# Will this change to a Trainium2 kernel pass its check?

The kernel runs 3 model parts in a row (bertl, mixerl, mpt1b) on the 8 cores of one Trainium2 chip. It is written with Tile and Bass and kept as a source tree under src/, which a build step joins into one file. The check builds it, runs it in the instruction-level simulator with the race detector on, and compares the outputs with a reference. The source before the change passes.

## The change

~~~diff
--- a/src/bertl/attention.py
+++ b/src/bertl/attention.py
@@ -32,10 +32,12 @@
     run(inproj.queries_keys(k, 1, 320, dve=True))
     while k.rows_due:
         scores.rows(k)
-    other = scores.both(k, 1, ((0, 1), (1, 4)), banks=(6, 7, 2, 3))
+    k.max_banks = (6, 7, 2, 3)
+    other = scores.both(k, 1, ((0, 1), (1, 4)))
     weave(inproj.values(k, 0), other)
     scores.rows(k)
     weave(inproj.values(k, 1), other)
+    k.max_banks = (6, 7)
     return other
 def attention(k):
     a = k.a
--- a/src/bertl/scores.py
+++ b/src/bertl/scores.py
@@ -1,12 +1,12 @@
 from src.bertl.inproj import turn
 from src.common.ctx import ALU, AX
-def maxima(k, b, i0, n, banks):
+def maxima(k, b, i0, n):
     nc, a, s = k.nc, k.a, k.s
     tiles = slice(5 * b + i0, 5 * b + i0 + n)
     keys = b * 640
     for i in range(n + 1):
         for h in range(2):
-            c = banks[(2 * i + h) % len(banks)]
+            c = k.max_banks[(2 * i + h) % len(k.max_banks)]
             bank = a.bank(c)
             s.pe.wait(k.free[c], k.qk_ready[b, h])
             for t in range(n) if i == n else (i,):
@@ -41,7 +41,7 @@
     k.free[i] = line.mark(copy(out=a["q1"][0:2, cols], in_=a.bank(i)[0:2, : n * 128]))
     for t in range(5 * b + i0, 5 * b + i0 + n):
         k.row_ready[t] = k.free[i]
-def both(k, b, parts, banks=(6, 7)):
+def both(k, b, parts):
     for i0, n in parts:
-        yield from maxima(k, b, i0, n, banks)
+        yield from maxima(k, b, i0, n)
 
--- a/src/common/ctx.py
+++ b/src/common/ctx.py
@@ -14,4 +14,5 @@
         self.p_free = [None] * 4
         self.xt_ready, self.qk_ready, self.v_ready, self.row_ready, self.rows_due = {}, {}, {}, {}, []
         self.summed = self.rec_free = None
+        self.max_banks = (6, 7)
 
~~~

## Review

The diff moves the bank list of maxima from an argument bound at the generator's creation to the attribute k.max_banks, read at every step. The first hunk lies in src/bertl/attention.py. Which code creates, weaves and resumes the generator other, and what runs after k.max_banks returns to (6, 7)?

~~~text
$ cat -n src/bertl/attention.py | sed -n '1,75p'
1	from itertools import chain
2	from src.bertl import inproj, probs, scores
3	from src.common.order import run, weave
4	from src.common.section import Section
5	def columns(k):
6	    nc, a, s = k.nc, k.a, k.s
7	    out = a.bank(7)[:, :22]
8	    s.dve.wait(s.pe.mark(nc.tensor.matmul(out, lhsT=a["vecs0"][:], rhs=a["ident"][:22, :22], start=True, stop=True)))
9	    k.free[7] = s.dve.mark(nc.vector.tensor_copy(out=a["cols0"][:], in_=out))
10	    s.act.wait(k.free[7])
11	    s.dve.wait(k.free[7])
12	def idle(k, n):
13	    a = k.a
14	    for _ in range(n):
15	        rhs = a["ones"][:].unsqueeze(1).broadcast_to([128, 4, 128])
16	        k.nc.tensor.matmul(a.bank(6).rearrange("p (a b) -> p a b", a=4), lhsT=a["ones"][:], rhs=rhs, start=True, stop=True)
17	def project(k):
18	    flips = lambda tiles, dve: chain(*(inproj.flip_tile(k, j, dve) for j in tiles))
19	    for j in range(5):
20	        run(inproj.flip_tile(k, j))
21	        idle(k, 2 if j < 3 else 0)
22	    columns(k)
23	    run(inproj.queries_keys(k, 0, 0, dve=True))
24	    run(flips((5,), True))
25	    run(inproj.queries_keys(k, 0, 320, dve=True))
26	    other = scores.both(k, 0, ((0, 4), (4, 1)))
27	    weave(flips((6, 7, 8, 9), False), other)
28	    scores.rows(k) if k.rows_due else None
29	    weave(inproj.queries_keys(k, 1, 0), other)
30	    run(other)
31	    scores.rows(k)
32	    run(inproj.queries_keys(k, 1, 320, dve=True))
33	    while k.rows_due:
34	        scores.rows(k)
35	    other = scores.both(k, 1, ((0, 1), (1, 4)), banks=(6, 7, 2, 3))
36	    weave(inproj.values(k, 0), other)
37	    scores.rows(k)
38	    weave(inproj.values(k, 1), other)
39	    return other
40	def attention(k):
41	    a = k.a
42	    with Section(k, "attention") as s:
43	        steps = probs.pipeline(k, project(k))
44	        while next(steps) < 2:
45	            pass
46	        s.ends(s.dve.last(), a["mixA"])
47	        run(steps)
48	        names = [f"x{j}" for j in range(10)] + [f"p{i}" for i in range(4)]
49	        names += ["xT0", "xT1", "ident", "wq", "wk", "wv", "vecs0", "cols0", "q0", "q1", "k0", "k1", "v", "bv", "nm", "part", "neg", "ls", "rec"]
50	        for line in (s.pe, s.act, s.dve):
51	            s.ends(line.last(), *(a[n] for n in names))
52	        for bank in range(0, 8, 2):
53	            s.ends(k.free[bank], a.pairs[bank // 2])
54	            s.ends(k.free[bank + 1], a.pairs[bank // 2])
55	        s.ends(s.dve.last(), a["mixB"], a["ones"])
~~~

Lines 35 to 39 create other, weave it with two values generators and return it; lines 43 to 47 hand it to probs.pipeline. The diff resets k.max_banks before that return, so any leftover steps would see (6, 7). In scores.py, the file of the second hunk, where does maxima yield, mark k.free and use each bank's content?

~~~text
$ cat -n src/bertl/scores.py | sed -n '1,50p'
1	from src.bertl.inproj import turn
2	from src.common.ctx import ALU, AX
3	def maxima(k, b, i0, n, banks):
4	    nc, a, s = k.nc, k.a, k.s
5	    tiles = slice(5 * b + i0, 5 * b + i0 + n)
6	    keys = b * 640
7	    for i in range(n + 1):
8	        for h in range(2):
9	            c = banks[(2 * i + h) % len(banks)]
10	            bank = a.bank(c)
11	            s.pe.wait(k.free[c], k.qk_ready[b, h])
12	            for t in range(n) if i == n else (i,):
13	                lhsT = a[f"q{h}"][:, (5 * b + i0 + t) * 128 : (5 * b + i0 + t + 1) * 128]
14	                kh = a[f"k{h}"]
15	                out, rhs = (bank, kh[:, keys : keys + 512]) if i < n else (bank[:, t * 128 : (t + 1) * 128], kh[:, keys + 512 : keys + 640])
16	                mm = nc.tensor.matmul(out, lhsT=lhsT, rhs=rhs, start=True, stop=True)
17	            s.dve.wait(s.pe.mark(mm))
18	            if i < n:
19	                out, src = a["part"][:, 5 * b + i0 + i, 1 - h, 0:1], bank
20	            else:
21	                out, src = a["part"][:, tiles, 1 - h, 1], bank[:, : n * 128].rearrange("p (t r) -> p t r", t=n)
22	            k.free[c] = last = s.dve.mark(nc.vector.tensor_reduce(out=out, in_=src, axis=AX.X, op=ALU.max))
23	            yield
24	    s.dve.wait(last)
25	    neg, cols = a["neg"][:, tiles], a["nm"][:, tiles, :].rearrange("p t (h z) -> p t h z", h=2)
26	    high, low = cols[:, :, :, 0], cols[:, :, :, 1]
27	    s.dve.wait(s.dve.mark(nc.vector.tensor_reduce(out=neg, in_=a["part"][:, tiles], axis=AX.X, op=ALU.max, negate=True)))
28	    s.dve.wait(s.dve.mark(nc.vector.tensor_copy(out=high, in_=neg)))
29	    k.rows_due.append((b, i0, n, s.dve.mark(nc.vector.tensor_tensor(out=low, in0=neg, in1=high, op=ALU.subtract))))
30	def rows(k, bank=None):
31	    nc, a, s = k.nc, k.a, k.s
32	    b, i0, n, neg = k.rows_due.pop(0)
33	    i = bank or turn(k)
34	    s.pe.wait(k.free[i], neg)
35	    for t in range(n):
36	        mm = nc.tensor.matmul(a.bank(i)[:, t * 128 : (t + 1) * 128], lhsT=a["nm"][:, 5 * b + i0 + t, :], rhs=a["ident"][:], start=True, stop=True)
37	    line, copy = (s.dve, nc.vector.tensor_copy) if bank else (s.act, nc.scalar.copy)
38	    line.wait(s.pe.mark(mm))
39	    cols = slice((5 * b + i0) * 128, (5 * b + i0 + n) * 128)
40	    copy(out=a["q0"][64:66, cols], in_=a.bank(i)[64:66, : n * 128])
41	    k.free[i] = line.mark(copy(out=a["q1"][0:2, cols], in_=a.bank(i)[0:2, : n * 128]))
42	    for t in range(5 * b + i0, 5 * b + i0 + n):
43	        k.row_ready[t] = k.free[i]
44	def both(k, b, parts, banks=(6, 7)):
45	    for i0, n in parts:
46	        yield from maxima(k, b, i0, n, banks)
~~~

Line 9 picks the bank, line 11 waits on k.free of that bank and line 22 replaces the mark, with a yield at line 23 after each step; the tail at lines 24 to 29 appends rows_due. The leftover steps go to probs.pipeline, named at line 43 of attention.py. Where does probs.py resume the generator, and which banks does it use meanwhile?

~~~text
$ cat -n src/bertl/probs.py | sed -n '1,75p'
1	from src.bertl.scores import rows
2	from src.common.ctx import ACT, ALU
3	from src.common.order import run
4	LAG = 2
5	CHUNKS = ((0, 0, 3, "A", 0, 1), (0, 3, 2, "A", 3, 1), (1, 0, 1, "A", 5, 0), (1, 1, 4, "B", 0, 0))
6	def score(k, c, r):
7	    nc, a, s = k.nc, k.a, k.s
8	    b, t0, n = CHUNKS[c][:3]
9	    w = n * 128
10	    cols = slice((5 * b + t0) * 128, (5 * b + t0 + n) * 128)
11	    keys = slice((5 * b + r) * 128, (5 * b + r + 1) * 128)
12	    i = k.pair_turn = (k.pair_turn + 1) % 2
13	    slot = k.p_turn = (k.p_turn + 1) % 4
14	    s.pe.wait(k.free[2 * i], k.free[2 * i + 1], *(k.row_ready[5 * b + t] for t in range(t0, t0 + n)))
15	    for h in range(2):
16	        mm = nc.tensor.matmul(a.pairs[i][:, h, :w], lhsT=a[f"k{h}"][:, keys], rhs=a[f"q{h}"][:, cols], start=True, stop=True)
17	    s.act.wait(s.pe.mark(mm), k.p_free[slot])
18	    e = s.act.mark(nc.scalar.activation(out=a[f"p{slot}"][:, :, :w], in_=a.pairs[i][:, :, :w], func=ACT.Exp, scale=0.125))
19	    k.free[2 * i] = k.free[2 * i + 1] = e
20	    return e, slot
21	def add(k, c, r, e, slot):
22	    nc, a, s = k.nc, k.a, k.s
23	    b, _, n = CHUNKS[c][:3]
24	    w, bank = n * 128, 4 + 2 * (c % 2)
25	    s.pe.wait(e, k.free[bank], k.free[bank + 1], k.v_ready[b])
26	    for h in range(2):
27	        lhsT = a["v"][:, 5 * b + r, 128 * h : 128 * h + 128]
28	        mm = nc.tensor.matmul(a.bank(bank + h)[:, :w], lhsT=lhsT, rhs=a[f"p{slot}"][:, h, :w], start=r == 0, stop=r == 4)
29	    k.p_free[slot] = k.summed = s.pe.mark(mm)
30	def divide(k, c):
31	    nc, a, s = k.nc, k.a, k.s
32	    _, _, n, group, m0, _ = CHUNKS[c]
33	    w, bank = n * 128, 4 + 2 * (c % 2)
34	    b0, b1, ls, rec = a.bank(bank)[:, :w], a.bank(bank + 1)[:, :w], a["ls"][:, :w], a["rec"][:, :w]
35	    if c == 1:
36	        s.dve.wait(k.summed, k.rec_free)
37	        nc.vector.reciprocal(out=rec[0:64], in_=b0[64:128])
38	        e = s.dve.mark(nc.vector.reciprocal(out=rec[64:128], in_=b1[0:64]))
39	    else:
40	        s.act.wait(k.summed, k.rec_free)
41	        nc.scalar.activation(out=ls[0:64], in_=b0[64:128], func=ACT.Ln)
42	        s.act.wait(s.act.mark(nc.scalar.activation(out=ls[64:128], in_=b1[0:64], func=ACT.Ln)))
43	        e = s.act.mark(nc.scalar.activation(out=rec, in_=ls, func=ACT.Exp, scale=-1.0))
44	    view = "p (j s q) -> p j s q"
45	    out = a["mix" + group][:].rearrange("p s (j q) -> p j s q", q=16)[:, m0 : m0 + n]
46	    s.dve.wait(e)
47	    for h, src in enumerate((b0, b1)):
48	        hp = slice(64 * h, 64 * h + 64)
49	        i0, i1 = (x[hp].rearrange(view, s=8, q=16) for x in (src, rec))
50	        k.free[bank + h] = k.rec_free = s.dve.mark(nc.vector.tensor_tensor(out=out[hp], in0=i0, in1=i1, op=ALU.mult))
51	def pipeline(k, maxima):
52	    steps = [(c, r) for c in range(len(CHUNKS)) for r in range(5)]
53	    made, due, done = [], {}, -1
54	    for i in range(len(steps) + LAG):
55	        if i < len(steps):
56	            made.append(score(k, *steps[i]))
57	        if i < 3:
58	            run(maxima, 2 if i < 2 else None)
59	        if i >= LAG:
60	            c, r = steps[i - LAG]
61	            add(k, c, r, *made[i - LAG])
62	            if r == 4:
63	                due[i + CHUNKS[c][5]] = c
64	        if i == 3:
65	            rows(k, bank=6)
66	        if i in due:
67	            done = due[i]
68	            divide(k, done)
69	        yield done
~~~

Lines 36 and 38 of attention.py advance other by weave, imported from src.common.order at line 3, and the count of steps taken before line 39 decides how many remain after the reset. How does weave interleave its two generators, and when does it stop?

~~~text
$ cat -n src/common/order.py | sed -n '1,40p'
1	_END = object()
2	def run(steps, n=None):
3	    while n is None or n > 0:
4	        if next(steps, _END) is _END:
5	            return
6	        if n is not None:
7	            n -= 1
8	def weave(steps, other, ratio=1):
9	    while next(steps, _END) is not _END:
10	        run(other, ratio)
~~~

In order.py weave takes one step of other per yield of the first generator. In probs.py lines 57 and 58 resume the leftover two steps at a time, then to the end at i == 2; score waits on the k.free of its pair. How many yields has inproj.values, named at line 36 of attention.py, and which banks do it and turn use?

~~~text
$ cat -n src/bertl/inproj.py | sed -n '1,75p'
1	from src.bertl.config import COL
2	from src.common.ctx import ACT, ALU
3	def flip_tile(k, j, dve=True):
4	    nc, a, s = k.nc, k.a, k.s
5	    x, out = a[f"x{j}"], a[f"xT{j // 5}"]
6	    c = slice(j % 5 * 128, (j % 5 + 1) * 128)
7	    k.xt_ready[j] = []
8	    for half in range(2):
9	        i = 2 * (j % 2) + half
10	        bank = a.bank(i)
11	        s.pe.wait(k.free[i])
12	        for n in range(4):
13	            f = 4 * half + n
14	            mm = nc.tensor.matmul(bank[:, n * 128 : (n + 1) * 128], lhsT=x[:, f::8], rhs=a["ident"][:], start=True, stop=True)
15	        full = s.pe.mark(mm)
16	        src, dst = bank.rearrange("p (n t) -> p n t", n=4), out[:, 4 * half : 4 * half + 4, c]
17	        if half and dve:
18	            s.dve.wait(full)
19	            k.free[i] = s.dve.mark(nc.vector.tensor_copy(out=dst, in_=src))
20	        else:
21	            s.act.wait(full)
22	            k.free[i] = s.act.mark(nc.scalar.copy(out=dst, in_=src))
23	        k.xt_ready[j].append(k.free[i])
24	        yield
25	def turn(k):
26	    k.turns += 1
27	    return 4 + k.turns % 2
28	def queries_keys(k, b, c0, dve=False):
29	    nc, a, s = k.nc, k.a, k.s
30	    cols = slice(b * 640 + c0, b * 640 + c0 + 320)
31	    for w, bias, out in (("wq", "b_q", "q"), ("wk", "b_k", "k")):
32	        i = turn(k)
33	        bank = a.bank(i)[:, :320]
34	        s.pe.wait(k.free[i], *(m for j in range(5 if c0 else 3) for m in k.xt_ready[5 * b + j]))
35	        for n in range(8):
36	            mm = nc.tensor.matmul(bank, lhsT=a[w][:, n, :], rhs=a[f"xT{b}"][:, n, c0 : c0 + 320], start=n == 0, stop=n == 7)
37	            if n in (2, 5):
38	                yield
39	        full = s.pe.mark(mm)
40	        for h in range(2):
41	            hp = slice(64 * h, 64 * h + 64)
42	            col = a["cols0"][hp, COL[bias] : COL[bias] + 1]
43	            line = s.dve if h and dve else s.act
44	            line.wait(full)
45	            if h and dve:
46	                inst = nc.vector.tensor_scalar(out=a[out + "1"][hp, cols], in0=bank[hp], scalar1=col, scalar2=None, op0=ALU.add)
47	            else:
48	                inst = nc.scalar.activation(out=a[f"{out}{h}"][hp, cols], in_=bank[hp], func=ACT.Identity, bias=col)
49	            k.qk_ready[b, h] = line.mark(inst)
50	        k.free[i] = [k.qk_ready[b, 0], k.qk_ready[b, 1]]
51	        yield
52	def values(k, b):
53	    nc, a, s = k.nc, k.a, k.s
54	    for t0, n in ((0, 4), (4, 1)):
55	        i = turn(k)
56	        bank = a.bank(i)
57	        s.pe.wait(k.free[i], *(m for j in range(5) for m in k.xt_ready[5 * b + j]))
58	        for t in range(n):
59	            for f in range(8):
60	                lhsT = a[f"xT{b}"][:, f, (t0 + t) * 128 : (t0 + t + 1) * 128]
61	                out = bank[:, t * 128 : (t + 1) * 128]
62	                nc.tensor.matmul(out, lhsT=lhsT, rhs=a["wv"][:, f, :], start=f == 0, stop=False)
63	            mm = nc.tensor.matmul(out, lhsT=a["ones"][:], rhs=a["bv"][:], start=False, stop=True)
64	            if t < n - 1:
65	                yield
66	        s.act.wait(s.pe.mark(mm))
67	        src = bank[:, : n * 128].rearrange("p (t h e) -> p t h e", t=n, h=2)
68	        dst = a["v"][:, 5 * b + t0 : 5 * b + t0 + n, :].rearrange("p t (x e) -> p t x e", x=4)[:, :, 0:4:3, :]
69	        k.free[i] = s.act.mark(nc.scalar.copy(out=dst, in_=src))
70	        k.v_ready[b] = k.free[i]
71	        yield
~~~

k.free, k.pair_turn and k.max_banks live on the context object. Where over the whole of src are the line class, its wait and mark, the bank and pair views and the initial k.free and turns defined?

~~~text
$ grep -rnE 'max_banks|pair_turn|k\.turn|self\.(free|turn)|def (wait|mark|last|bank|ends|both|maxima)\b|pairs\b|^class ' src
src/mpt1b/norm.py:16:            bank = a.pairs[2][:, half, :256]
src/mpt1b/norm.py:26:            s.ends(e, a["pnT"], a.pairs[2])
src/mpt1b/finish.py:10:                c, bank = slice(512 * n, 512 * n + 512), a.pairs[2][:16, n, :]
src/mpt1b/finish.py:16:        s.ends(e, a["odd"], a.pairs[2])
src/mpt1b/finish.py:27:        s.ends(e, a[f"y2_{i}"], a["odd"], a.pairs[2 + i % 4 // 2])
src/bertl/secondnorm.py:10:            bank = a.pairs[SUMS][:rows, n, :]
src/bertl/secondnorm.py:15:        s.ends(m, a.pairs[SUMS], a["sel" + g], *(a[f"rp{j}"] for j in js))
src/bertl/secondnorm.py:25:            m = s.dve.mark(nc.vector.tensor_tensor(out=x, in0=a.pairs[SUMS][:rows, n, :], in1=x, op=ALU.add))
src/bertl/secondnorm.py:27:        s.ends(m, a.pairs[SUMS])
src/bertl/inproj.py:26:    k.turns += 1
src/bertl/inproj.py:27:    return 4 + k.turns % 2
src/bertl/probs.py:12:    i = k.pair_turn = (k.pair_turn + 1) % 2
src/bertl/probs.py:16:        mm = nc.tensor.matmul(a.pairs[i][:, h, :w], lhsT=a[f"k{h}"][:, keys], rhs=a[f"q{h}"][:, cols], start=True, stop=True)
src/bertl/probs.py:18:    e = s.act.mark(nc.scalar.activation(out=a[f"p{slot}"][:, :, :w], in_=a.pairs[i][:, :, :w], func=ACT.Exp, scale=0.125))
src/bertl/outproj.py:10:        bank = a.pairs[pair][:rows, n, :]
src/bertl/outproj.py:24:        m = s.dve.mark(nc.vector.tensor_tensor(out=a[sn][:rows, c], in0=a.pairs[pair][:rows, n, :], in1=a["xb" + g][:, c], op=ALU.add))
src/bertl/outproj.py:40:        s.ends(m, x1T, a.pairs[pair], a["cols0"])
src/bertl/outproj.py:47:        k.s.ends(m, k.a.pairs[ROWS["B"][3]])
src/bertl/outproj.py:52:        k.s.ends(m, k.a["nrmB"], k.a.pairs[ROWS["B"][3]])
src/bertl/attention.py:53:            s.ends(k.free[bank], a.pairs[bank // 2])
src/bertl/attention.py:54:            s.ends(k.free[bank + 1], a.pairs[bank // 2])
src/bertl/scores.py:3:def maxima(k, b, i0, n, banks):
src/bertl/scores.py:44:def both(k, b, parts, banks=(6, 7)):
src/common/flip.py:4:    banks, full = [a.pairs[pair][:, half, : 4 * rows] for half in range(2)], []
src/common/warm.py:6:        out = a.pairs[pair][:, 0, :].rearrange("p (a b) -> p a b", a=4)
src/common/warm.py:9:        s.ends(s.pe.mark(mm), a["ones"], a.pairs[pair])
src/common/section.py:1:class Line:
src/common/section.py:4:    def mark(self, inst):
src/common/section.py:8:    def wait(self, *marks):
src/common/section.py:15:    def last(self):
src/common/section.py:17:class Sems:
src/common/section.py:21:        self.turn = 0
src/common/section.py:23:        self.turn += 1
src/common/section.py:24:        return self.sets[self.turn % len(self.sets)]
src/common/section.py:25:class Section:
src/common/section.py:39:    def ends(self, mark, *tensors):
src/common/ctx.py:8:class Ctx:
src/common/ctx.py:12:        self.free = [None] * 8
src/common/ctx.py:13:        self.turns = self.pair_turn = self.p_turn = self.unit = 0
src/common/arena.py:26:class Arena:
(60 lines in all)
~~~

values yields five times (lines 64, 65 and 71, n of 4 and 1), so two calls take ten steps of fourteen and four remain; lines 55 and 56 use turn's banks 4 and 5. The grep places Line and Section in src/common/section.py. What do mark and wait record, do the semaphores count per engine, and what does Section end?

~~~text
$ cat -n src/common/section.py | sed -n '1,60p'
1	class Line:
2	    def __init__(self, section, eng, sem):
3	        self.section, self.eng, self.sem, self.n, self.seen = section, eng, sem, 0, {}
4	    def mark(self, inst):
5	        inst.then_inc(self.sem, 1)
6	        self.n += 1
7	        return self, self.n
8	    def wait(self, *marks):
9	        for m in marks:
10	            if isinstance(m, list):
11	                self.wait(*m)
12	            elif m is not None and m[0].section is self.section and self.seen.get(m[0], 0) < m[1]:
13	                self.eng.wait_ge(m[0].sem, m[1])
14	                self.seen[m[0]] = m[1]
15	    def last(self):
16	        return (self, self.n) if self.n else None
17	class Sems:
18	    def __init__(self, tc):
19	        names = ("pe", "act", "dve", "pool")
20	        self.sets = [{n: tc.alloc_semaphore(f"{n}_{i}") for n in names} for i in range(3)]
21	        self.turn = 0
22	    def take(self):
23	        self.turn += 1
24	        return self.sets[self.turn % len(self.sets)]
25	class Section:
26	    def __init__(self, k, name):
27	        self.k, self.name = k, name
28	    def __enter__(self):
29	        nc, sems = self.k.nc, self.k.sems.take()
30	        self.pe = Line(self, nc.tensor, sems["pe"])
31	        self.act = Line(self, nc.scalar, sems["act"])
32	        self.dve = Line(self, nc.vector, sems["dve"])
33	        self.pool = Line(self, nc.gpsimd, sems["pool"])
34	        self.done = {}
35	        self.k.s = self
36	        self.guard = self.k.tc.tile_critical(name=self.name, done=self.done)
37	        self.guard.__enter__()
38	        return self
39	    def ends(self, mark, *tensors):
40	        if mark[0].section is self:
41	            self.done.setdefault((mark[0].sem, mark[1]), []).extend(t[:] for t in tensors)
42	    def __exit__(self, *exc):
43	        if exc[0] is None:
44	            for line in (self.pe, self.act, self.dve, self.pool):
45	                if line.n:
46	                    self.done.setdefault((line.sem, line.n), [])
47	        return self.guard.__exit__(*exc)
~~~

That grep also places class Arena at line 26 of src/common/arena.py, while the diff keeps the matmul outputs of maxima in a.bank(c). Which PSUM bytes stand behind bank and pairs, and could bank 6 or 7 share bytes with another bank or tile while the leftover steps run?

~~~text
$ cat -n src/common/arena.py | sed -n '1,75p'
1	from src.common.ctx import BF, F32
2	BASE = 16512
3	SIZE = 212800
4	BYTES = {BF: 2, F32: 4}
5	def plan_of(layers):
6	    plan = {}
7	    for rows in layers:
8	        for name, row in rows.items():
9	            assert name not in plan, name
10	            plan[name] = row
11	    return plan
12	def check(plan):
13	    spans = []
14	    for name, (off, shape, dt, first, last) in plan.items():
15	        size = BYTES[dt]
16	        for n in shape[1:]:
17	            size *= n
18	        assert off % 32 == 0 and off + size <= SIZE, (name, off, size)
19	        spans.append((off, off + size, first, last, name))
20	    spans.sort()
21	    for i, (lo, hi, first, last, name) in enumerate(spans):
22	        for lo2, hi2, first2, last2, name2 in spans[i + 1 :]:
23	            if lo2 >= hi:
24	                break
25	            assert last < first2 or last2 < first, f"{name} [{lo}, {hi}) and {name2} [{lo2}, {hi2}) share bytes in one phase"
26	class Arena:
27	    def __init__(self, nc, plan):
28	        check(plan)
29	        self.nc, self.plan, self.placed = nc, plan, {}
30	        self.pairs = [nc.alloc_psum_tensor(f"pair{i}", [128, 2, 512], F32) for i in range(4)]
31	    def __getitem__(self, name):
32	        if name not in self.placed:
33	            off, shape, dt, _, _ = self.plan[name]
34	            self.placed[name] = self.nc.alloc_sbuf_tensor_at(name, list(shape), dt, offset=BASE + off)
35	        return self.placed[name]
36	    def bank(self, i):
37	        return self.pairs[i // 2][:, i % 2, :]
~~~

The grep places Ctx in src/common/ctx.py, with self.free at line 12 and the turns at line 13, so the first score takes pair 1 if pair_turn is still 0. Does the file give slots or aliases that would reject k.max_banks, and what are the starting values of p_free and the ready tables?

~~~text
$ cat -n src/common/ctx.py | sed -n '1,30p'
1	from concourse import mybir
2	BF = mybir.dt.bfloat16
3	F32 = mybir.dt.float32
4	I32 = mybir.dt.int32
5	ACT = mybir.ActivationFunctionType
6	ALU = mybir.AluOpType
7	AX = mybir.AxisListType
8	class Ctx:
9	    def __init__(self, tc, ins, outs):
10	        self.tc, self.nc, self.ins, self.outs = tc, tc.nc, ins, outs
11	        self.a = self.sems = self.stream = self.pid = self.s = None
12	        self.free = [None] * 8
13	        self.turns = self.pair_turn = self.p_turn = self.unit = 0
14	        self.p_free = [None] * 4
15	        self.xt_ready, self.qk_ready, self.v_ready, self.row_ready, self.rows_due = {}, {}, {}, {}, []
16	        self.summed = self.rec_free = None
~~~

section.py closes the count question: one semaphore per engine line, monotonic wait_ge on marks already emitted; arena.py gives each bank its own half of a pair; ctx.py has no slots and pair_turn 0. The diff drops the banks parameter of both and maxima. Do further callers, positional bank arguments, or other k.free and row_ready writers appear in src?

~~~text
$ grep -rnE 'both\(|maxima\(|banks=|Ctx\(|__slots__|attention\(|pipeline\(|\.free\b|"part"|row_ready|p_free' src
src/mpt1b/finish.py:11:                s.pe.wait(k.free[4 + n])
src/mpt1b/finish.py:14:                e = k.free[4 + n] = s.act.mark(nc.scalar.copy(out=a["odd"][:, g, c], in_=bank))
src/bertl/inproj.py:11:        s.pe.wait(k.free[i])
src/bertl/inproj.py:19:            k.free[i] = s.dve.mark(nc.vector.tensor_copy(out=dst, in_=src))
src/bertl/inproj.py:22:            k.free[i] = s.act.mark(nc.scalar.copy(out=dst, in_=src))
src/bertl/inproj.py:23:        k.xt_ready[j].append(k.free[i])
src/bertl/inproj.py:34:        s.pe.wait(k.free[i], *(m for j in range(5 if c0 else 3) for m in k.xt_ready[5 * b + j]))
src/bertl/inproj.py:50:        k.free[i] = [k.qk_ready[b, 0], k.qk_ready[b, 1]]
src/bertl/inproj.py:57:        s.pe.wait(k.free[i], *(m for j in range(5) for m in k.xt_ready[5 * b + j]))
src/bertl/inproj.py:69:        k.free[i] = s.act.mark(nc.scalar.copy(out=dst, in_=src))
src/bertl/inproj.py:70:        k.v_ready[b] = k.free[i]
src/bertl/probs.py:14:    s.pe.wait(k.free[2 * i], k.free[2 * i + 1], *(k.row_ready[5 * b + t] for t in range(t0, t0 + n)))
src/bertl/probs.py:17:    s.act.wait(s.pe.mark(mm), k.p_free[slot])
src/bertl/probs.py:19:    k.free[2 * i] = k.free[2 * i + 1] = e
src/bertl/probs.py:25:    s.pe.wait(e, k.free[bank], k.free[bank + 1], k.v_ready[b])
src/bertl/probs.py:29:    k.p_free[slot] = k.summed = s.pe.mark(mm)
src/bertl/probs.py:50:        k.free[bank + h] = k.rec_free = s.dve.mark(nc.vector.tensor_tensor(out=out[hp], in0=i0, in1=i1, op=ALU.mult))
src/bertl/probs.py:51:def pipeline(k, maxima):
src/bertl/plan.py:3:    "part": (4384, (128, 10, 2, 2), F32, 0, 1),
src/bertl/outproj.py:26:    k.free[2 * pair] = k.free[2 * pair + 1] = m
src/bertl/attention.py:9:    k.free[7] = s.dve.mark(nc.vector.tensor_copy(out=a["cols0"][:], in_=out))
src/bertl/attention.py:10:    s.act.wait(k.free[7])
src/bertl/attention.py:11:    s.dve.wait(k.free[7])
src/bertl/attention.py:26:    other = scores.both(k, 0, ((0, 4), (4, 1)))
src/bertl/attention.py:35:    other = scores.both(k, 1, ((0, 1), (1, 4)), banks=(6, 7, 2, 3))
src/bertl/attention.py:40:def attention(k):
src/bertl/attention.py:43:        steps = probs.pipeline(k, project(k))
src/bertl/attention.py:49:        names += ["xT0", "xT1", "ident", "wq", "wk", "wv", "vecs0", "cols0", "q0", "q1", "k0", "k1", "v", "bv", "nm", "part", "neg", "ls", "rec"]
src/bertl/attention.py:53:            s.ends(k.free[bank], a.pairs[bank // 2])
src/bertl/attention.py:54:            s.ends(k.free[bank + 1], a.pairs[bank // 2])
src/bertl/scores.py:3:def maxima(k, b, i0, n, banks):
src/bertl/scores.py:11:            s.pe.wait(k.free[c], k.qk_ready[b, h])
src/bertl/scores.py:19:                out, src = a["part"][:, 5 * b + i0 + i, 1 - h, 0:1], bank
src/bertl/scores.py:21:                out, src = a["part"][:, tiles, 1 - h, 1], bank[:, : n * 128].rearrange("p (t r) -> p t r", t=n)
src/bertl/scores.py:22:            k.free[c] = last = s.dve.mark(nc.vector.tensor_reduce(out=out, in_=src, axis=AX.X, op=ALU.max))
src/bertl/scores.py:27:    s.dve.wait(s.dve.mark(nc.vector.tensor_reduce(out=neg, in_=a["part"][:, tiles], axis=AX.X, op=ALU.max, negate=True)))
src/bertl/scores.py:34:    s.pe.wait(k.free[i], neg)
src/bertl/scores.py:41:    k.free[i] = line.mark(copy(out=a["q1"][0:2, cols], in_=a.bank(i)[0:2, : n * 128]))
src/bertl/scores.py:43:        k.row_ready[t] = k.free[i]
src/bertl/scores.py:44:def both(k, b, parts, banks=(6, 7)):
(49 lines in all)
~~~

The printed part of the grep shows both called at attention.py lines 26 and 35, and line 46 of the scores.py listing calls maxima from both; the diff drops the banks argument at attention.py line 35 and scores.py line 46 and leaves the call at attention.py line 26, which passes none, as it is. It places part in src/bertl/plan.py line 3, and arena.py line 25 rejects sharing within phases. Do part, nm, neg, q, k, p, ls, rec or mix share SBUF bytes, so that a PE wait dropped in the leftover steps could matter?

~~~text
$ cat -n src/bertl/plan.py | sed -n '1,60p'
1	from src.common.ctx import BF, F32
2	PLAN = {
3	    "part": (4384, (128, 10, 2, 2), F32, 0, 1),
4	    "bv": (4544, (128, 128), BF, 0, 0),
5	    "neg": (4800, (128, 10, 2), F32, 0, 0),
6	    "wo": (34816, (128, 8, 1024), BF, 0, 1),
7	    "hidB": (38912, (128, 4, 4, 128), BF, 3, 3),
8	    "wu": (51200, (128, 8, 512), BF, 0, 3),
9	    "wd": (59392, (128, 4, 1024), BF, 0, 3),
10	    "recvA": (86016, (128, 8, 96), BF, 0, 1),
11	    "recvB": (87552, (128, 8, 64), BF, 0, 1),
12	    "y0B": (86016, (64, 1024), BF, 4, 5),
13	    "allxA0": (88576, (128, 8, 8, 48), BF, 0, 2),
14	    "allxA1": (94720, (128, 8, 8, 48), BF, 0, 2),
15	    "allxB": (100864, (128, 8, 8, 64), BF, 1, 3),
16	    "xT0": (129536, (128, 8, 640), BF, 0, 0),
17	    "xT1": (139776, (128, 8, 640), BF, 0, 0),
18	    "s": (133632, (128, 1024), F32, 1, 3),
19	    "t": (137728, (128, 1024), F32, 1, 3),
20	    "s2": (141824, (128, 1024), F32, 1, 4),
21	    "x1TA": (145920, (128, 2, 8, 48), BF, 1, 1),
22	    "t2": (145920, (128, 1024), F32, 2, 4),
23	    "wq": (150016, (128, 8, 128), BF, 0, 0),
24	    "wk": (152064, (128, 8, 128), BF, 0, 0),
25	    "wv": (154112, (128, 8, 128), BF, 0, 0),
26	    "q0": (156160, (128, 1280), BF, 0, 1),
27	    "q1": (158720, (128, 1280), BF, 0, 1),
28	    "k0": (161280, (128, 1280), BF, 0, 1),
29	    "k1": (163840, (128, 1280), BF, 0, 1),
30	    "v": (168960, (128, 10, 256), BF, 0, 1),
31	    "nm": (174080, (128, 10, 128), BF, 0, 1),
32	    "mixA": (176640, (128, 8, 96), BF, 0, 1),
33	    "mixB": (178176, (128, 8, 64), BF, 0, 1),
34	    "xbA": (183808, (96, 1024), F32, 0, 1),
35	    "xbB": (187904, (64, 1024), F32, 0, 1),
36	    "xoA": (202240, (96, 1024), BF, 0, 1),
37	    "xoB": (204288, (64, 1024), BF, 0, 1),
38	    "nrmB": (192000, (64, 1024), BF, 1, 2),
39	    "nrmA": (196096, (96, 1024), BF, 1, 1),
40	    "r_bab": (198144, (96, 1024), F32, 0, 2),
41	    "x1TB": (202240, (128, 8, 64), BF, 2, 2),
42	    "hidA0": (203264, (128, 4, 3, 128), BF, 2, 2),
43	    "hidA1": (206336, (128, 4, 3, 128), BF, 2, 2),
44	    "y0A": (209408, (96, 1024), BF, 2, 4),
45	}
46	for _i, _n in enumerate(("bo", "ga", "ba", "gm", "bm", "bd")):
47	    PLAN["r_" + _n] = (67584 + 2048 * _i, (96, 1024), BF, 0, 4 if _n in ("gm", "bm") else 2)
48	for _i in range(4):
49	    PLAN[f"p{_i}"] = (109056 + 2048 * _i, (128, 2, 512), BF, 1, 1)
50	PLAN["ls"] = (117248, (128, 512), F32, 1, 1)
51	PLAN["rec"] = (119296, (128, 512), F32, 1, 1)
52	for _j in range(10):
53	    PLAN[f"x{_j}"] = (109056 + 2048 * _j, (128, 1024), BF, 0, 0)
54	for _j in range(6):
55	    PLAN[f"part{_j}"] = (109056 + 2048 * _j, (128, 1024), BF, 2, 3)
56	    PLAN[f"rp{_j}"] = (121344 + 2048 * _j, (128, 1024), BF, 1, 3)
57	for _j in range(4):
58	    PLAN[f"part{6 + _j}"] = (43008 + 2048 * _j, (128, 1024), BF, 3, 4)
59	    PLAN[f"rp{6 + _j}"] = (100864 + 2048 * _j, (128, 1024), BF, 4, 4)
~~~

The lines of attention.py, scores.py and probs.py put leftover steps 6 to 9 on banks 6, 7, 6, 7, each behind a DVE mark on PE, while the old bank 2 and 3 steps also waited on the ACT exp. How do the libraries describe the order of accesses on one engine and through semaphores for the race detector?

~~~text
$ grep -rnE 'race detect|in.order|program order|happens.before' docs
(library or docs, not printed)
~~~

plan.py puts p0 to p3 on x0 to x3, ls on x4 and rec on x5, in different phases; score's ACT write follows its PE mark. docs/trainium-docs/memories/02-psum.md asks at line 206 that two engines' accesses to one PSUM bank and quadrant be ordered by semaphores, and says at line 210 that matmuls start and finish in the order of the program, with a reservation for PSUM writes on different tiles. Does any hazard remain once the leftover steps use banks 6, 7, 6, 7?

## Verdict

1. Change: maxima reads k.max_banks at each step. inproj.values yields 4 + 1 = 5 times per call (lines 54-71), so attention.py lines 36 and 38 take 10 of part (0,1)'s 4 and part (1,4)'s 10 yields. Steps 6-9 of part (1,4) run in probs.pipeline after the reset: banks 2, 3, 6, 7 become 6, 7, 6, 7.
2. Bank overwrite, closed: scores.py line 11 waits on the same c that line 22 marks. Steps 6 and 7 wait for the DVE reduces of steps 4 and 5; steps 8 and 9 for those of 6 and 7.
3. Lost wait on banks 2 and 3, closed: score at i=0 (pair 1) waits for steps 2 and 3; at i=2 it waits for its own exp (probs.py lines 14, 19).
4. Later users of 6 and 7, closed: rows(bank=6) waits k.free[6] from step 8 (line 34); add of chunk 1 waits both banks (line 25).
5. SBUF, closed: p slots lie on x0-x3, but probs.py line 17 puts ACT behind PE's mark, after the flips. part's columns are unchanged, and line 24 still waits.
6. Counts and cycles, closed: each line increments its own semaphore and waits name marks already emitted (section.py lines 4-14). The same marks are made.
7. rows_due, closed: the fifth step fills it before line 37; the tail still runs at i=2, before i=3.
The weightiest risk, the mid-generator bank switch, moves each step's wait along with its bank.

Forecast: passes.

## The check

~~~text
tile_stack_bertl_mixerl_mpt1b.py: 40 modules, 1297 lines
Relative error of output 0 in the simulator: 3.099e-03
Relative error of output 1 in the simulator: 4.718e-03
Relative error of output 2 in the simulator: 5.452e-03
1 passed
~~~

## What the pass rests on

The verdict's run printed 1 passed with three relative errors from 3.099e-03 to 5.452e-03. After the reset, steps 6 to 9 share banks 6 and 7 with steps 4 and 5 and each other. Is the k.free wait of line 11 what keeps PE from overwriting them before DVE has reduced them?

In src/bertl/scores.py the k.free[c] wait of line 11 keeps the PE matmuls of steps 6 to 9 off banks 6 and 7 until the DVE tensor_reduce of the previous step there has finished. The patch drops it for batch 1 once k.max_banks is (6, 7), so for leftover steps 6 to 9 alone. Score's waits at i=0 reach the marks of steps 2 and 3, and those lines show no PE wait for steps 4 to 7 in time. The matmuls then meet the reduces unordered, so a data race on banks 6 and 7 should follow.

~~~diff
--- a/src/bertl/scores.py
+++ b/src/bertl/scores.py
@@ -8,7 +8,7 @@
         for h in range(2):
             c = k.max_banks[(2 * i + h) % len(k.max_banks)]
             bank = a.bank(c)
-            s.pe.wait(k.free[c], k.qk_ready[b, h])
+            s.pe.wait(k.free[c] if b == 0 or len(k.max_banks) == 4 else None, k.qk_ready[b, h])
             for t in range(n) if i == n else (i,):
                 lhsT = a[f"q{h}"][:, (5 * b + i0 + t) * 128 : (5 * b + i0 + t + 1) * 128]
                 kh = a[f"k{h}"]
~~~

Data race: the build should succeed, then the race detector likely reports a RaceCondition in pair3 between the PE matmul of scores.py line 16 and the DVE tensor_reduce of line 22.

~~~text
tile_stack_bertl_mixerl_mpt1b.py: 40 modules, 1297 lines
E   concourse.bass_interp.WorkerRaceCondition: Worker process crashed during simulation: 1 (exit code 1), 2 (exit code 1), 3 (exit code 1), 4 (exit code 1), 5 (exit code 1), 6 (exit code 1), 7 (exit code 1), 8 (exit code 1)
E   Worker 1 raised bass_rust.PsumBankConflict: PSUM bank conflict (core 0): PE WRITE(pair3) and the earlier DVE READ(pair3) both use PSUM bank 6, partitions 0-31, and nothing orders them: the earlier instruction is DVE instruction #59 and engine PE is only synchronized with DVE instructions through #58. Two engines may not access one 2048-byte PSUM bank within the same 32-partition quadrant at the same time, reads included and whether or not their bytes overlap (here partitions 0-127 on DVE and 0-127 on PE): the bank is one single-ported RAM per partition and the hardware does not arbitrate. On trn2 the NEFF runs to completion and NRT reports TRAINIUM_NC_ERROR_TYPE_PSUM_COLLISION (NRT_EXEC_COMPLETED_WITH_ERR, code 1004), a colliding read can return corrupted data and a colliding Activation or DVE write is mostly dropped; measured for every pairing of a PE write, an Activation read or write and a DVE read or write in one block, clean across quadrants and across banks. Order the two with a semaphore wait, or put them on different banks. (neuron-cc's scheduler fences such pairs, in a p
E   Prior Instruction I-867 : DVE TensorReduce wait:S[pe_2]>=58 out=[dt.float32@timed_kernel/part_553_set+34:[[40, 128], [1, 1]]] in=[dt.float32@pair3_set:[[1024, 128], [1, 512]]] op=AluOpType.max axis=AxisListType.X  update:S[dve_2]++1 layer=timed_kernel
E   Current Instruction I-891 :  PE Matmult out=[dt.float32@pair3_set:[[1024, 128], [1, 512]]] in=[dt.bfloat16@timed_kernel/k0_181_set+640:[[1280, 128], [1, 512]], dt.bfloat16@timed_kernel/q0_179_set+1152:[[1280, 128], [1, 128]]] start_tensor_calc=True stop_tensor_calc=True tile_size=(128, 128) tile_position=(0, 0)  update:S[pe_2]++1 layer=timed_kernel
E   Prior READ AP: PhysicalAccessPattern(ap=[[1024, 128], [1, 512]], offset=0, dtype=dt.float32, dynamic_ap_info=None, memref='pair3', memsetref='pair3_set', shape_register=None, bass_ap=None)
E   Current WRITE AP: PhysicalAccessPattern(ap=[[1024, 128], [1, 512]], offset=0, dtype=dt.float32, dynamic_ap_info=None, memref='pair3', memsetref='pair3_set', shape_register=None, bass_ap=None)
E   Prior Instruction Traceback:
E     File "test_sim_stack_bertl_mixerl_mpt1b.py", line 1161, in test_tile_stack_bertl_mixerl_mpt1b
E       _rtest()
E     File "test_sim_stack_bertl_mixerl_mpt1b.py", line 867, in test_tile_stack_bertl_mixerl_mpt1b
E       _ret = tile_stack_bertl_mixerl_mpt1b_kernel(tc, ins, outs)
E     File "src/main.py:6, in tile_stack_bertl_mixerl_mpt1b_kernel
E       schedule__run(tc, ins, outs)
E     File "src/schedule.py:39, in schedule__run
E       schedule__first_link(k)
E     File "src/schedule.py:55, in schedule__first_link
E       bertl_attention__attention(k)
E     File "src/bertl/attention.py:45, in bertl_attention__attention
E       steps = bertl_probs__pipeline(k, bertl_attention__project(k))
E     File "src/bertl/attention.py:39, in bertl_attention__project
E       common_order__weave(bertl_inproj__values(k, 1), other)
E     File "src/common/order.py:10, in common_order__weave
E       common_order__run(other, ratio)
E     File "src/common/order.py:4, in common_order__run
E       if next(steps, common_order___END) is common_order___END:
E     File "src/bertl/scores.py:46, in bertl_scores__both
E       yield from bertl_scores__maxima(k, b, i0, n)
E     File "src/bertl/scores.py:22, in bertl_scores__maxima
E       k.free[c] = last = s.dve.mark(nc.vector.tensor_reduce(out=out, in_=src, axis=common_ctx__AX.X, op=common_ctx__ALU.max))
E   Current Instruction Traceback:
E     File "test_sim_stack_bertl_mixerl_mpt1b.py", line 1161, in test_tile_stack_bertl_mixerl_mpt1b
E       _rtest()
E     File "test_sim_stack_bertl_mixerl_mpt1b.py", line 867, in test_tile_stack_bertl_mixerl_mpt1b
E       _ret = tile_stack_bertl_mixerl_mpt1b_kernel(tc, ins, outs)
E     File "src/main.py:6, in tile_stack_bertl_mixerl_mpt1b_kernel
E       schedule__run(tc, ins, outs)
E     File "src/schedule.py:39, in schedule__run
E       schedule__first_link(k)
E     File "src/schedule.py:55, in schedule__first_link
E       bertl_attention__attention(k)
...
E       yield from bertl_scores__maxima(k, b, i0, n)
E     File "src/bertl/scores.py:16, in bertl_scores__maxima
E       mm = nc.tensor.matmul(out, lhsT=lhsT, rhs=rhs, start=True, stop=True)
E   (The other workers' errors are in this exception's `raised`, and on stderr.)
1 failed
~~~

## Why

In src/bertl/scores.py, maxima picks bank c, makes PE wait on k.free[c], and stores the DVE tensor_reduce's mark under that same c before it yields. The reset of k.max_banks in src/bertl/attention.py moves leftover steps 6 and 7 from banks 2 and 3 to 6 and 7; steps 8 and 9 keep their banks and wait on the newer marks. The changed kernel passed. With that wait dropped for these four steps alone, WorkerRaceCondition named a PsumBankConflict: a PE write to pair3, bank 6, against DVE instruction #59, while PE was synchronized through #58. This bears out the wait on bank 6; the runs do not isolate bank 7 or the later steps. In these runs, maxima held when each step waited on k.free of its own bank, and failed when leftover steps skipped it.

Read before the verdict: src/bertl/attention.py:1-75, src/bertl/scores.py:1-50, src/bertl/probs.py:1-75, src/common/order.py:1-40, src/bertl/inproj.py:1-75, src/common/section.py:1-60, src/common/arena.py:1-75, src/common/ctx.py:1-30, src/bertl/plan.py:1-60.
